# Will this change to a Trainium2 kernel pass its check?

The kernel runs 3 model parts in a row (tinyllama, hgrn, minicpm2) on the 8 cores of one Trainium2 chip. It is written with Tile and Bass and kept as a source tree under src/, which a build step joins into one file. The check builds it, runs it in the instruction-level simulator with the race detector on, and compares the outputs with a reference. The source before the change passes.

## The change

~~~diff
--- a/src/common/arena.py
+++ b/src/common/arena.py
@@ -9,9 +9,15 @@
     "parts": 12288,
     "work": 16512,
 }
-class Bank:
-    def __init__(self, tensor):
-        self.tensor, self.f, self.h = tensor, tensor[:], tensor[:].bitcast(BF16)
+class Placed:
+    def __init__(self, arena, tensor):
+        self.arena, self.tensor, self.name, self.shape = arena, tensor, tensor.name, tensor.shape
+    def __getitem__(self, key):
+        self.arena.touched[self.name] = self
+        return self.tensor[key]
+class Bank(Placed):
+    f = property(lambda self: self[:])
+    h = property(lambda self: self[:].bitcast(BF16))
 class Ring:
     def __init__(self, banks):
         self.left = [(b, ()) for b in banks]
@@ -21,7 +27,7 @@
         self.left.append((bank, marks))
 class Arena:
     def __init__(self, nc, stack):
-        self.nc, self.placed, self.retired = nc, [], {}
+        self.nc, self.touched, self.retired = nc, {}, {}
         pad = -nc.sbuf_base % 32
         base = nc.sbuf_base + pad
         self.slab = stack.enter_context(nc.sbuf_tensor("arena", [128, pad + sum(AREAS.values())], U8))
@@ -29,7 +35,7 @@
         for name, size in AREAS.items():
             self.start[name], self.end[name], self.used[name] = base, base + size, base
             base += size
-        self.banks = [Bank(stack.enter_context(nc.psum_tensor(f"bank{i}", [128, 512], F32))) for i in range(8)]
+        self.banks = [Bank(self, stack.enter_context(nc.psum_tensor(f"bank{i}", [128, 512], F32))) for i in range(8)]
         self.small, self.wide = Ring(self.banks[0:2]), Ring(self.banks[2:8])
     def tile(self, area, name, shape, dtype=BF16, at=None):
         size = (4 if dtype == F32 else 2) * _product(shape[1:])
@@ -37,9 +43,7 @@
         assert offset + size <= self.end[area], f"{name}: {size} bytes at {offset - self.start[area]} of area {area}"
         if at is None:
             self.used[area] = -(-(offset + size) // 32) * 32
-        t = self.nc.alloc_sbuf_tensor_at(name, list(shape), dtype, offset=offset)
-        self.placed.append(t)
-        return t
+        return Placed(self, self.nc.alloc_sbuf_tensor_at(name, list(shape), dtype, offset=offset))
     def retire(self, tensors, marks):
         for t in tensors:
             self.retired[t.name] = [m for m in marks if m]
--- a/src/common/context.py
+++ b/src/common/context.py
@@ -1,4 +1,4 @@
-from contextlib import ExitStack
+from contextlib import ExitStack, contextmanager
 from src.common.arena import Arena
 from src.common.exchange import Exchange
 from src.common.order import Holds, Progress
@@ -7,8 +7,8 @@
         self.tc, self.nc, self.ins, self.outs = tc, tc.nc, ins, outs
         self.stack = ExitStack()
         self.arena = Arena(tc.nc, self.stack)
-        self.hold = Holds()
-        self.pe, self.act, self.dve, self.pool = (Progress(tc, n) for n in ("pe", "act", "dve", "pool"))
+        self.section, self.hold = None, Holds(self)
+        self.pe, self.act, self.dve, self.pool = self.counters = [Progress(self, n) for n in ("pe", "act", "dve", "pool")]
         self.exchange = Exchange(self)
         self.pids = {}
         self.stream = self.consts = self.squared = None
@@ -17,7 +17,18 @@
             self.pids[engine.engine] = engine.partition_id()
         return self.pids[engine.engine]
     def progress(self):
-        return [c.now() for c in (self.pe, self.act, self.dve, self.pool)]
+        return [c.now() for c in self.counters]
+    @contextmanager
+    def critical(self, name):
+        self.section, self.arena.touched, done = name, {}, {}
+        for c in self.counters:
+            c.count = 0
+        with self.tc.tile_critical(name=name, done=done):
+            yield
+            for x in self.arena.touched.values():
+                for m in self.arena.retired.get(x.name, self.progress()):
+                    if m and m.section in (None, name):
+                        done.setdefault((m.sem, m.value), []).append(x.tensor[:])
     def hold_pool(self, *marks):
         self.hold(self.nc.gpsimd, self.pool.now(), *marks)
     def inputs(self, layer):
--- a/src/common/order.py
+++ b/src/common/order.py
@@ -1,23 +1,25 @@
 from collections import namedtuple
-Mark = namedtuple("Mark", "sem value")
+Mark = namedtuple("Mark", "sem value section", defaults=(None,))
 class Progress:
-    def __init__(self, tc, name):
-        self.sem, self.count = tc.alloc_semaphore(name), 0
+    def __init__(self, cx, name):
+        self.cx, self.sem, self.count = cx, cx.tc.alloc_semaphore(name), 0
     def tick(self, inst):
         inst.then_inc(self.sem, 1)
         self.count += 1
-        return Mark(self.sem, self.count)
+        return self.now()
     def now(self):
-        return Mark(self.sem, self.count) if self.count else None
+        return Mark(self.sem, self.count, self.cx.section) if self.count else None
 class Holds:
-    def __init__(self):
-        self.passed = {}
+    def __init__(self, cx):
+        self.cx, self.passed = cx, {}
     def __call__(self, engine, *marks):
         for m in marks:
-            if m is None or self.passed.get((engine.engine, m.sem.name), 0) >= m.value:
+            if m is None or m.section not in (None, self.cx.section):
                 continue
-            engine.wait_ge(m.sem, m.value)
-            self.passed[engine.engine, m.sem.name] = m.value
+            key = engine.engine, m.sem.name, m.section
+            if self.passed.get(key, 0) < m.value:
+                engine.wait_ge(m.sem, m.value)
+                self.passed[key] = m.value
 def run(*stages):
     for s in stages:
         for _ in s:
--- a/src/schedule.py
+++ b/src/schedule.py
@@ -1,6 +1,4 @@
-from collections import defaultdict
 from types import SimpleNamespace
-from concourse.mybir import EngineType
 from src.common.consts import Consts
 from src.common.context import Context
 from src.common.order import pause, run, step, weave
@@ -15,11 +13,17 @@
     cx = Context(tc, ins, outs)
     with cx.stack:
         t, h, m = states(cx)
-        done = {}
-        with tc.tile_critical(name="layers", done=done):
-            body(cx, t, h, m)
-            finished(cx, done, h, m)
-        stores(cx, h, m)
+        with cx.critical("prompt"):
+            prompt(cx, t, h, m)
+        with cx.critical("recurrence"):
+            recurrence(cx, t, h, m)
+        store_y0(cx, h)
+        with cx.critical("decode_attention"):
+            decode_attention(cx, h, m)
+        store_y1(cx, h)
+        with cx.critical("decode_feed_forward"):
+            decode_feed_forward(cx, m)
+        cx.nc.sync.dma_start(out=outs[2][:, :], in_=m.p.y2all[:].rearrange("p c n -> p (c n)"))
 def states(cx):
     t, h, m = SimpleNamespace(), SimpleNamespace(), SimpleNamespace()
     ti, hi, mi = cx.inputs("tinyllama"), cx.inputs("hgrn"), cx.inputs("minicpm2")
@@ -43,7 +47,7 @@
     h.y0all, h.y0T, h.y0, h.trailed, h.done, h.gate_free = t.y0all, t.y0T, t.y0, [None, None], [None, None], [None, None]
     m.keys = {}
     return t, h, m
-def body(cx, t, h, m):
+def prompt(cx, t, h, m):
     three = range(3)
     t.vectors.clear()
     cx.stream.advance()
@@ -55,12 +59,12 @@
     for i in three:
         t_entry.entry(cx, t, i)
     t_weights.shape_rotary(cx, t.p)
-    projects, attends, outputs, x1s, ins, outs, y0s = ([f(cx, t, i) for i in three] for f in (t_project.project, t_attend.attend, t_output.output, t_output.finish, t_in.ffn_in, t_out.ffn_out, t_out.finish))
     t.own.load()
     t_weights.own_columns(cx, t.p)
     t.vectors.load(t.vectors.cleared)
     h_weights.bias(cx, h.p)
     m_weights.rotary(cx, m.p)
+    projects, attends, outputs, x1s, ins, outs, t.ends = ([f(cx, t, i) for i in three] for f in (t_project.project, t_attend.attend, t_output.output, t_output.finish, t_in.ffn_in, t_out.ffn_out, t_out.finish))
     warm(cx, 8, t.p.hT[0][:, 0:4, :].rearrange("p k t -> p (k t)"), *t.hT[0])
     step(*projects[:2])
     run(projects[0])
@@ -84,44 +88,44 @@
     m_weights.shape_rotary(cx, m.p)
     run(ins[2])
     run(outs[0], outs[1])
-    step(y0s[0])
-    weave(outs[2], y0s[0])
-    step(y0s[1])
-    h.glu_done = t.glu_done
-    h.trail_free = [t.down[2]]
+    step(t.ends[0])
+    weave(outs[2], t.ends[0])
+    run(t.ends[1])
+def recurrence(cx, t, h, m):
+    three = range(3)
+    h.glu_done, h.trail_free = t.glu_done, [t.down[2]]
     h_gates.join_columns(cx, h)
-    gates, h_x1s, h_ins = ([f(cx, h, i) for i in three] for f in (h_gates.gates, h_output.finish, h_in.ffn_in))
+    gates, x1s, ins = ([f(cx, h, i) for i in three] for f in (h_gates.gates, h_output.finish, h_in.ffn_in))
     part = cx.exchange.ends("part")
-    weave(gates[0], y0s[1])
-    step(y0s[2])
-    weave(gates[1], y0s[2])
-    h.msg_free = cx.exchange.ends("y0")
-    h.flow_free = [t.y0[2]]
+    run(gates[0])
+    step(t.ends[2])
+    weave(gates[1], t.ends[2])
+    h.msg_free, h.flow_free = cx.exchange.ends("y0"), [t.y0[2]]
     run(h_output.output(cx, h, 0, 0, *part))
     run(h_output.output(cx, h, 1, 1, *part))
     run(gates[2])
-    step(h_x1s[0])
-    weave(h_output.output(cx, h, 2, 0, *cx.exchange.ends("s0")), h_x1s[0])
-    step(h_x1s[1])
-    weave(h_ins[0], h_x1s[1])
-    step(h_x1s[2])
-    weave(h_out.ffn_out(cx, h, 0, 1, *cx.exchange.ends("s1")), h_x1s[2])
-    run(h_ins[1])
+    step(x1s[0])
+    weave(h_output.output(cx, h, 2, 0, *cx.exchange.ends("s0")), x1s[0])
+    step(x1s[1])
+    weave(ins[0], x1s[1])
+    step(x1s[2])
+    weave(h_out.ffn_out(cx, h, 0, 1, *cx.exchange.ends("s1")), x1s[2])
+    run(ins[1])
     run(h_out.ffn_out(cx, h, 1, 0, *cx.exchange.ends("s2")))
     h_out.finish(cx, h, 0)
-    run(h_ins[2])
+    run(ins[2])
     h_out.send_rows(cx, h, 0)
-    cx.arena.retire([*t.p.mixed, *t.p.x1all, t.p.wide_junk, *h.p.y0T, *h.p.x1all], cx.progress())
     run(h_out.ffn_out(cx, h, 2, 1, *cx.exchange.ends("half0")))
-    m.hidden_free = cx.pe.now()
-    cx.stream.free("wd2", m.hidden_free)
+    cx.stream.free("wd2", cx.pe.now())
+    for i in three:
+        cx.arena.retire([h.p.y0all[i]], [h.y0all[i]])
+def decode_attention(cx, h, m):
     keys = m_cache.turn_keys(cx, m)
     for _ in range(5):
         step(keys)
     h_out.finish(cx, h, 1)
     h_out.finish(cx, h, 2)
-    m.y1 = h.y1[2]
-    m.early_free = [h.x1[2]]
+    m.y1, m.early_free, m.hidden_free = h.y1[2], [h.x1[2]], cx.pe.now()
     m_entry.entry(cx, m)
     m.seen["x"] = m.xall
     m_project.clear_queries(cx, m)
@@ -131,24 +135,21 @@
     m_project.project(cx, m)
     m_scores.scores(cx, m)
     m_values.values(cx, m)
+    for i in range(3):
+        cx.arena.retire([h.p.y1all[i]], [h.y1all[i]])
+def decode_feed_forward(cx, m):
     m_output.output(cx, m)
     m_ffn.ffn_in(cx, m)
     m_ffn.ffn_out(cx, m)
     cx.exchange.finish()
-def finished(cx, done, h, m):
-    for x, mark in [(h.p.y0all[i], h.y0all[i]) for i in range(3)] + [(h.p.y1all[i], h.y1all[i]) for i in range(3)] + [(m.p.y2all, m.y2all)]:
-        cx.arena.retire([x], [mark])
-    for x in [*cx.arena.placed, *(b.tensor for b in cx.arena.banks)]:
-        for mark in cx.arena.retired.get(x.name, cx.progress()):
-            done.setdefault((mark.sem, mark.value), []).append(x[:])
-def stores(cx, h, m):
-    nc, outs = cx.nc, cx.outs
-    with cx.tc.manual_schedule(engines={EngineType.SP}):
-        for i in range(3):
-            y0 = outs[0][128 * i : 128 * i + 128, :]
-            nc.sync.dma_start(out=y0[:, 0:NEXT_D].rearrange("t (c n) -> t c n", c=8), in_=h.p.y0all[i][:, :, 0:NEXT])
-            nc.sync.dma_start(out=y0[:, NEXT_D:].rearrange("t (c n) -> t c n", c=8), in_=h.p.y0all[i][:, :, NEXT:])
-        for i in range(3):
-            nc.sync.dma_start(out=outs[1][128 * i : 128 * i + 128, :], in_=h.p.y1all[i][:].rearrange("p c n -> p (c n)"))
-        nc.sync.dma_start(out=outs[2][:, :], in_=m.p.y2all[:].rearrange("p c n -> p (c n)"))
+    cx.arena.retire([m.p.y2all], [m.y2all])
+def store_y0(cx, h):
+    nc, out = cx.nc, cx.outs[0]
+    for i in range(3):
+        rows = out[128 * i : 128 * i + 128, :]
+        nc.sync.dma_start(out=rows[:, 0:NEXT_D].rearrange("t (c n) -> t c n", c=8), in_=h.p.y0all[i][:, :, 0:NEXT])
+        nc.sync.dma_start(out=rows[:, NEXT_D:].rearrange("t (c n) -> t c n", c=8), in_=h.p.y0all[i][:, :, NEXT:])
+def store_y1(cx, h):
+    for i in range(3):
+        cx.nc.sync.dma_start(out=cx.outs[1][128 * i : 128 * i + 128, :], in_=h.p.y1all[i][:].rearrange("p c n -> p (c n)"))
 
~~~

## Review

The change splits one critical section named layers into four, resets the Progress counts at each, and skips marks whose section is another one. Question for the documentation: where does it describe tile_critical, its done argument and the semaphores used inside a body, especially across two sections?

~~~text
$ grep -rnE 'tile_critical|done=' docs
(library or docs, not printed)
~~~

The docs search points to 02-tile.md lines 118 to 160 for critical sections. Question: how do done values count at entry, and what is required of the listed tensors, waits and semaphores?

~~~text
$ cat -n docs/trainium-docs/programming-models/02-tile.md | sed -n '112,172p'
(library or docs, not printed)
~~~

The docs (02-tile.md, sections with `done=`) showed that listed values count from section entry, that Tile holds each instruction inside a section back until prior work on the tensors it accesses is over, that later code which depends on what the section did with a listed tile waits for that tile's value, and that the build halts where Tile can tell by counting that a body falls short of the largest listed value. Question: which instructions increment the exchange's in and out semaphores, and who waits for them?

~~~text
$ cat -n src/common/exchange.py | sed -n '1,60p'
1	from src.common.order import Mark
2	from src.common.types import F32, I32
3	class Exchange:
4	    ARRIVALS = 16
5	    def __init__(self, cx):
6	        self.cx, self.sent = cx, []
7	    def gather(self, name, every, mine, *after):
8	        return self._send(name, every, mine, after, repeat="R p f -> S p R f")
9	    def scatter(self, name, every, mine, *after):
10	        return self._send(name, every, mine, after, rearrange="R p (S f) -> S p R f")
11	    def _send(self, name, every, mine, after, **pattern):
12	        cx, pool = self.cx, self.cx.nc.gpsimd
13	        arrived, done = (cx.tc.alloc_semaphore(f"{name}_{end}") for end in ("in", "out"))
14	        cx.hold(pool, *after)
15	        pool.remote_dma_broadcast_einops(every.bitcast(I32), mine.bitcast(I32), remote_sem=arrived, local_sem=done, **pattern)
16	        end = Mark(done, pool.remote_dma_broadcast_local_sem_inc)
17	        self.sent.append((name, end))
18	        return Mark(arrived, self.ARRIVALS)
19	    def open(self):
20	        cx, t = self.cx, self.cx.consts.minus_half
21	        every = cx.arena.tile("const", "hello", [128, 8, 1], F32)
22	        self.opened = self.gather("hello", every[:], t[:], cx.consts.half_ready)
23	    def ends(self, *kinds):
24	        return [end for name, end in self.sent if name.startswith(kinds)]
25	    def finish(self):
26	        self.cx.hold(self.cx.nc.gpsimd, self.opened, *self.ends(""))
~~~

Question for all of src/: where are exchange marks made, waited for and given on as y0all, y1all, y2all, trail_free, msg_free, flow_free or ends?

~~~text
$ grep -rnE 'exchange\.|y0all|y1all|y2all|msg_free|flow_free|trail_free' src
src/minicpm2/output.py:18:    s.x1all = cx.exchange.gather("x13", p.xall[1][:], p.xm[1][:], end, stat)
src/minicpm2/values.py:34:    s.mixall = cx.exchange.gather("mix3", p.mixall[:], p.mix[:].rearrange("p g i c -> p (g i c)"), end)
src/minicpm2/plan.py:13:    p.y2all = tile("parts", "y2all", [N, 8, OWN], at=1536)
src/minicpm2/ffn.py:28:    s.hall = cx.exchange.gather("hid3", p.hall[:], p.hT[:], end)
src/minicpm2/ffn.py:38:    s.y2all = cx.exchange.gather("y2", p.y2all[:], p.y2[:], end)
src/minicpm2/entry.py:24:    s.xall = cx.exchange.gather("x3", p.xall[0][:], p.xm[0][:], end, stat)
src/schedule.py:39:    for s, names in ((t, "r hT projected turned v qkT p_read pT_read attended mixT mixed x1 x1_turned hid parts down y0 y0all"), (h, "s x1 x1_turned hid y1 y1all")):
src/schedule.py:43:    h.y0all, h.y0T, h.y0, h.trailed, h.done, h.gate_free = t.y0all, t.y0T, t.y0, [None, None], [None, None], [None, None]
src/schedule.py:53:    cx.exchange.open()
src/schedule.py:91:    h.trail_free = [t.down[2]]
src/schedule.py:94:    part = cx.exchange.ends("part")
src/schedule.py:98:    h.msg_free = cx.exchange.ends("y0")
src/schedule.py:99:    h.flow_free = [t.y0[2]]
src/schedule.py:104:    weave(h_output.output(cx, h, 2, 0, *cx.exchange.ends("s0")), h_x1s[0])
src/schedule.py:108:    weave(h_out.ffn_out(cx, h, 0, 1, *cx.exchange.ends("s1")), h_x1s[2])
src/schedule.py:110:    run(h_out.ffn_out(cx, h, 1, 0, *cx.exchange.ends("s2")))
src/schedule.py:115:    run(h_out.ffn_out(cx, h, 2, 1, *cx.exchange.ends("half0")))
src/schedule.py:137:    cx.exchange.finish()
src/schedule.py:139:    for x, mark in [(h.p.y0all[i], h.y0all[i]) for i in range(3)] + [(h.p.y1all[i], h.y1all[i]) for i in range(3)] + [(m.p.y2all, m.y2all)]:
src/schedule.py:149:            nc.sync.dma_start(out=y0[:, 0:NEXT_D].rearrange("t (c n) -> t c n", c=8), in_=h.p.y0all[i][:, :, 0:NEXT])
src/schedule.py:150:            nc.sync.dma_start(out=y0[:, NEXT_D:].rearrange("t (c n) -> t c n", c=8), in_=h.p.y0all[i][:, :, NEXT:])
src/schedule.py:152:            nc.sync.dma_start(out=outs[1][128 * i : 128 * i + 128, :], in_=h.p.y1all[i][:].rearrange("p c n -> p (c n)"))
src/schedule.py:153:        nc.sync.dma_start(out=outs[2][:, :], in_=m.p.y2all[:].rearrange("p c n -> p (c n)"))
src/common/reduce.py:26:    return cx.exchange.scatter(name, every[:], stage[:].rearrange("p c n -> p (c n)"), *ends)
src/tinyllama/ffn_out.py:12:    s.parts[i] = yield from send_partial(cx, f"part{i}", p.stage[slot], p.parts[i], groups_of(NEXT, REST), hid, rows, here, s.hid[i], s.attended[2], *cx.exchange.ends("mix"))
src/tinyllama/ffn_out.py:26:    s.y0T[i] = cx.exchange.gather(f"y0t{i}", s.next.y0T[i][:], p.y0m[i][:], out, stat)
src/tinyllama/ffn_out.py:27:    s.y0all[i] = cx.exchange.gather(f"y0r{i}", s.next.y0all[i][:], y[:])
src/tinyllama/output.py:10:    s.mixed[i] = yield from send_partial(cx, f"mix{i}", p.stage[i % 2], p.mixed[i], groups_of(NEXT, REST), lhs, [w[:, k, :] for k in range(2)], here, s.mixT[i], *cx.exchange.ends(f"mix{i - 2}"))
src/tinyllama/output.py:25:    s.x1all[i] = cx.exchange.gather(f"x1{i}", p.x1all[i][:], p.x1m[i][:], end, stat)
src/hgrn/ffn_out.py:16:    s.y1all[i] = cx.exchange.gather(f"y1r{i}", s.p.y1all[i][:], s.p.y1[i][:], s.y1[i])
src/hgrn/gates.py:64:    cx.hold(nc.vector, feed, s.trailed[h], *(s.trail_free if i == 0 else ()))
src/hgrn/output.py:15:    cx.hold_pool(s.y0[i], p.b_o_in, *s.flow_free)
src/hgrn/output.py:19:            cx.hold_pool(*s.msg_free)
src/hgrn/output.py:28:    cx.hold(nc.scalar, *s.msg_free)
src/hgrn/output.py:32:    s.x1all[i] = cx.exchange.gather(f"x1_2{i}", p.x1all[i][:], p.x1m[i][:], end, stat, s.x1m_clear)
src/hgrn/plan.py:9:    p.y0all = [tile("mix", f"y0all{i}", [128, 8, 256], at=4096 * i) for i in three]
src/hgrn/plan.py:13:    p.y1all = [tile("entry", f"y1all{i}", [128, 8, 192], at=3072 * i) for i in three]
~~~

The lines showed that y0all marks are exchange arrivals made at tinyllama/ffn_out.py:27. The open hazard: y0all[0] and y0all[1] may be sent in prompt but retired only at the end of recurrence. Question: does finish send y0r in its last step, and what holds it?

~~~text
$ cat -n src/tinyllama/ffn_out.py | sed -n '1,40p'
1	from src.common.norm import squares
2	from src.common.pipes import turn_out
3	from src.common.reduce import add_parts, groups_of, send_partial
4	from src.common.types import ALU, F32
5	from src.tinyllama.config import HALF, NEXT, REST, T, WHOLE
6	def ffn_out(cx, s, i):
7	    p = s.p
8	    w, here = cx.stream.get("wd")
9	    hid = [p.hid[i][:, T * k : T * k + T] for k in range(WHOLE)] + [p.hid[i][0:HALF, T * WHOLE : T * WHOLE + T]]
10	    rows = [w[:, k, :] for k in range(WHOLE)] + [w[0:HALF, WHOLE, :]]
11	    slot = (2, 0, 1)[i]
12	    s.parts[i] = yield from send_partial(cx, f"part{i}", p.stage[slot], p.parts[i], groups_of(NEXT, REST), hid, rows, here, s.hid[i], s.attended[2], *cx.exchange.ends("mix"))
13	    s.down[i] = cx.pe.now()
14	    if i == 2:
15	        cx.stream.free("wd", s.down[i])
16	def finish(cx, s, i):
17	    nc, p = cx.nc, s.p
18	    bank, m = add_parts(cx, p.parts[i], slice(0, T), s.parts[i])
19	    y = p.y0[i]
20	    cx.hold(nc.vector, m, s.x1[i])
21	    s.y0[i] = end = cx.dve.tick(nc.vector.tensor_tensor(y[:], bank.f[:, 0:256], p.x1[:, i, :], ALU.add))
22	    cx.arena.wide.give(bank, end)
23	    yield
24	    out = turn_out(cx, y, 256, p.y0m[i], s.vectors.col("h_g_a", 2), end, s.vectors.ready)
25	    stat = squares(cx, p.junk[:, 0:NEXT], y[:, 0:NEXT], p.y0m[i][:].bitcast(F32)[:, 128:129], end)
26	    s.y0T[i] = cx.exchange.gather(f"y0t{i}", s.next.y0T[i][:], p.y0m[i][:], out, stat)
27	    s.y0all[i] = cx.exchange.gather(f"y0r{i}", s.next.y0all[i][:], y[:])
~~~

The arrivals of y1r0, y1r1 and y1r2 are made at hgrn/ffn_out.py:16, and the change runs finish for 0 in recurrence but retires y1all[0] in decode_attention. Question: does finish contain any wait for the arrival of y1r0, and what orders send_rows?

~~~text
$ cat -n src/hgrn/ffn_out.py | sed -n '1,60p'
1	from src.common.reduce import add_parts, groups_of, send_partial
2	from src.common.types import ALU
3	from src.hgrn.config import BLOCKS, OWN, T
4	def ffn_out(cx, s, i, slot, *free):
5	    p = s.p
6	    w, here = cx.stream.get("wd2")
7	    hid = [p.hid[i][:, T * k : T * k + T] for k in range(BLOCKS)]
8	    s.parts[i] = yield from send_partial(cx, f"half{i}", p.stage[slot], p.parts[i], groups_of(OWN), hid, [w[:, k, :] for k in range(BLOCKS)], here, s.hid[i], *free)
9	def finish(cx, s, i):
10	    nc, p = cx.nc, s.p
11	    bank, m = add_parts(cx, p.parts[i], slice(0, T), s.parts[i])
12	    cx.hold(nc.vector, m, s.x1[i])
13	    s.y1[i] = cx.dve.tick(nc.vector.tensor_tensor(p.y1[i][:], bank.f[:, 0:OWN], p.x1[:, i, :], ALU.add))
14	    cx.arena.wide.give(bank, s.y1[i])
15	def send_rows(cx, s, i):
16	    s.y1all[i] = cx.exchange.gather(f"y1r{i}", s.p.y1all[i][:], s.p.y1[i][:], s.y1[i])
~~~

hgrn/output.py lines 15 to 32 use msg_free, the local ends of the y0 sends, before gathering x1_2. Question: does a later message of each core follow the finish of its y0r sends?

~~~text
$ cat -n src/hgrn/output.py | sed -n '1,50p'
1	from src.common.norm import squares
2	from src.common.pipes import turn_out
3	from src.common.reduce import add_parts, groups_of, send_partial
4	from src.common.types import ALU, F32
5	from src.hgrn.config import HALF, OWN, T
6	def output(cx, s, i, slot, *free):
7	    p = s.p
8	    w, here = cx.stream.get("wo2")
9	    lhs = [p.sm[i][:, 0:T], p.sm[i][0:HALF, T : 2 * T]]
10	    s.mixed[i] = yield from send_partial(cx, f"s{i}", p.stage[slot], p.mixed[i], groups_of(OWN), lhs, [w[:, 0, :], w[0:HALF, 1, :]], here, *s.s[i], *free)
11	    if i == 2:
12	        cx.stream.free("wo2", cx.pe.now())
13	def finish(cx, s, i):
14	    nc, p = cx.nc, s.p
15	    cx.hold_pool(s.y0[i], p.b_o_in, *s.flow_free)
16	    res = cx.pool.tick(nc.gpsimd.tensor_tensor(p.res[:, i, :], p.y0[i][:, 0:OWN], p.b_o[:], ALU.add))
17	    if i == 0:
18	        for t in range(3):
19	            cx.hold_pool(*s.msg_free)
20	            s.x1m_clear = cx.pool.tick(nc.gpsimd.memset(p.x1m[t][64:128, T : 2 * T], 0.0))
21	    bank, m = add_parts(cx, p.mixed[i], slice(0, T), s.mixed[i])
22	    xb = p.xb[i % 2]
23	    cx.hold(nc.vector, m, res, s.x1_turned.get(i - 2))
24	    b = cx.dve.tick(nc.vector.tensor_tensor(xb[:], bank.f[:, 0:OWN], p.res[:, i, :], ALU.add))
25	    s.x1[i] = cx.dve.tick(nc.vector.tensor_tensor(p.x1[:, i, :], bank.f[:, 0:OWN], p.res[:, i, :], ALU.add))
26	    cx.arena.wide.give(bank, s.x1[i])
27	    yield
28	    cx.hold(nc.scalar, *s.msg_free)
29	    end = turn_out(cx, xb, OWN, p.x1m[i], s.vectors.col("h_g_m", 2), b)
30	    s.x1_turned[i] = cx.pe.now()
31	    stat = squares(cx, p.junk[:, 0:OWN], p.x1[:, i, :], p.x1m[i][:].bitcast(F32)[:, 128:129], s.x1[i])
32	    s.x1all[i] = cx.exchange.gather(f"x1_2{i}", p.x1all[i][:], p.x1m[i][:], end, stat, s.x1m_clear)
~~~

The order helpers decide how far step, weave and run carry a generator, and so in which section a send falls. Question: do run and weave finish their generators, and do hold and tick skip or repeat anything else?

~~~text
$ cat -n src/common/order.py | sed -n '1,50p'
1	from collections import namedtuple
2	Mark = namedtuple("Mark", "sem value")
3	class Progress:
4	    def __init__(self, tc, name):
5	        self.sem, self.count = tc.alloc_semaphore(name), 0
6	    def tick(self, inst):
7	        inst.then_inc(self.sem, 1)
8	        self.count += 1
9	        return Mark(self.sem, self.count)
10	    def now(self):
11	        return Mark(self.sem, self.count) if self.count else None
12	class Holds:
13	    def __init__(self):
14	        self.passed = {}
15	    def __call__(self, engine, *marks):
16	        for m in marks:
17	            if m is None or self.passed.get((engine.engine, m.sem.name), 0) >= m.value:
18	                continue
19	            engine.wait_ge(m.sem, m.value)
20	            self.passed[engine.engine, m.sem.name] = m.value
21	def run(*stages):
22	    for s in stages:
23	        for _ in s:
24	            pass
25	def step(*stages):
26	    for s in stages:
27	        next(s, None)
28	def pause(gaps):
29	    for _ in range(gaps):
30	        yield
31	def weave(main, *others):
32	    left = list(others)
33	    for _ in main:
34	        while left:
35	            if next(left[0], left) is left:
36	                left.pop(0)
37	                continue
38	            break
39	    run(*left)
~~~

Those lines showed y0r0 and y0r1 sent in prompt, no hold on a y0r or y1r arrival in either finish, and run and weave exhausting generators. Question: where do send_rows for 1 and 2 and other sends stand in decode_attention's unchanged lines, relative to y1r0?

~~~text
$ cat -n src/schedule.py | sed -n '80,154p'
80	    t_in.join_columns(cx, t)
81	    weave(ins[0], x1s[1], pause(5), x1s[2])
82	    run(ins[1])
83	    h_weights.forget_bias(cx, h)
84	    m_weights.shape_rotary(cx, m.p)
85	    run(ins[2])
86	    run(outs[0], outs[1])
87	    step(y0s[0])
88	    weave(outs[2], y0s[0])
89	    step(y0s[1])
90	    h.glu_done = t.glu_done
91	    h.trail_free = [t.down[2]]
92	    h_gates.join_columns(cx, h)
93	    gates, h_x1s, h_ins = ([f(cx, h, i) for i in three] for f in (h_gates.gates, h_output.finish, h_in.ffn_in))
94	    part = cx.exchange.ends("part")
95	    weave(gates[0], y0s[1])
96	    step(y0s[2])
97	    weave(gates[1], y0s[2])
98	    h.msg_free = cx.exchange.ends("y0")
99	    h.flow_free = [t.y0[2]]
100	    run(h_output.output(cx, h, 0, 0, *part))
101	    run(h_output.output(cx, h, 1, 1, *part))
102	    run(gates[2])
103	    step(h_x1s[0])
104	    weave(h_output.output(cx, h, 2, 0, *cx.exchange.ends("s0")), h_x1s[0])
105	    step(h_x1s[1])
106	    weave(h_ins[0], h_x1s[1])
107	    step(h_x1s[2])
108	    weave(h_out.ffn_out(cx, h, 0, 1, *cx.exchange.ends("s1")), h_x1s[2])
109	    run(h_ins[1])
110	    run(h_out.ffn_out(cx, h, 1, 0, *cx.exchange.ends("s2")))
111	    h_out.finish(cx, h, 0)
112	    run(h_ins[2])
113	    h_out.send_rows(cx, h, 0)
114	    cx.arena.retire([*t.p.mixed, *t.p.x1all, t.p.wide_junk, *h.p.y0T, *h.p.x1all], cx.progress())
115	    run(h_out.ffn_out(cx, h, 2, 1, *cx.exchange.ends("half0")))
116	    m.hidden_free = cx.pe.now()
117	    cx.stream.free("wd2", m.hidden_free)
118	    keys = m_cache.turn_keys(cx, m)
119	    for _ in range(5):
120	        step(keys)
121	    h_out.finish(cx, h, 1)
122	    h_out.finish(cx, h, 2)
123	    m.y1 = h.y1[2]
124	    m.early_free = [h.x1[2]]
125	    m_entry.entry(cx, m)
126	    m.seen["x"] = m.xall
127	    m_project.clear_queries(cx, m)
128	    run(keys)
129	    h_out.send_rows(cx, h, 1)
130	    h_out.send_rows(cx, h, 2)
131	    m_project.project(cx, m)
132	    m_scores.scores(cx, m)
133	    m_values.values(cx, m)
134	    m_output.output(cx, m)
135	    m_ffn.ffn_in(cx, m)
136	    m_ffn.ffn_out(cx, m)
137	    cx.exchange.finish()
138	def finished(cx, done, h, m):
139	    for x, mark in [(h.p.y0all[i], h.y0all[i]) for i in range(3)] + [(h.p.y1all[i], h.y1all[i]) for i in range(3)] + [(m.p.y2all, m.y2all)]:
140	        cx.arena.retire([x], [mark])
141	    for x in [*cx.arena.placed, *(b.tensor for b in cx.arena.banks)]:
142	        for mark in cx.arena.retired.get(x.name, cx.progress()):
143	            done.setdefault((mark.sem, mark.value), []).append(x[:])
144	def stores(cx, h, m):
145	    nc, outs = cx.nc, cx.outs
146	    with cx.tc.manual_schedule(engines={EngineType.SP}):
147	        for i in range(3):
148	            y0 = outs[0][128 * i : 128 * i + 128, :]
149	            nc.sync.dma_start(out=y0[:, 0:NEXT_D].rearrange("t (c n) -> t c n", c=8), in_=h.p.y0all[i][:, :, 0:NEXT])
150	            nc.sync.dma_start(out=y0[:, NEXT_D:].rearrange("t (c n) -> t c n", c=8), in_=h.p.y0all[i][:, :, NEXT:])
151	        for i in range(3):
152	            nc.sync.dma_start(out=outs[1][128 * i : 128 * i + 128, :], in_=h.p.y1all[i][:].rearrange("p c n -> p (c n)"))
153	        nc.sync.dma_start(out=outs[2][:, :], in_=m.p.y2all[:].rearrange("p c n -> p (c n)"))
~~~

The schedule shows send_rows(0) at line 113 in the recurrence part and rows 1 and 2 at 129 and 130, and no hold on a y1r0 arrival there. Question: where do the stubs or the Tile notes describe the remote broadcast's completion and the ordering of sends?

~~~text
$ grep -rnE 'local_sem (is|counts|reaches|rises|fires|incremen)|remote_sem (is|counts|reaches|rises|fires|incremen)|def remote_dma_broadcast_einops|def remote_dma_broadcast_local_sem_inc|[Ss]ends? .*(overtake|in order|arrive)' lib/concourse
(library or docs, not printed)
~~~

Question: does the entry of minicpm2 hold on any end of the y1r0 send before it gathers x3?

~~~text
$ cat -n src/minicpm2/entry.py | sed -n '1,40p'
1	from src.common.norm import squares
2	from src.common.types import ACT, F32
3	from src.minicpm2.config import FIRST, HALF, N, OWN
4	def entry(cx, s):
5	    nc, p = cx.nc, s.p
6	    gains = s.vectors.col("m_g_a", 2)
7	    y, pick = p.y1[2], cx.consts.eye[:, FIRST : FIRST + N]
8	    (rows, free_rows), (cols, free_cols) = cx.arena.wide.take(), cx.arena.small.take()
9	    cx.hold(nc.tensor, s.y1, *free_rows, *free_cols)
10	    nc.tensor.matmul(cols.f[:, 0:N], y[:, 0:128], pick, start=True, stop=True)
11	    m = cx.pe.tick(nc.tensor.matmul(cols.f[0:HALF, N : 2 * N], y[:, 128:OWN], pick, start=True, stop=True))
12	    r = cx.pe.tick(nc.tensor.matmul(rows.f[0:N, 0:OWN], pick, y[:], start=True, stop=True))
13	    for x in p.xm:
14	        cx.hold_pool(*s.early_free)
15	        clear = cx.pool.tick(nc.gpsimd.memset(x[:], 0.0))
16	    cx.hold(nc.scalar, m, clear)
17	    cx.act.tick(nc.scalar.activation(p.xm[0][:, 0:N], cols.f[:, 0:N], ACT.Copy, scale=gains[:, 0:1]))
18	    end = cx.act.tick(nc.scalar.activation(p.xm[0][0:HALF, N : 2 * N], cols.f[0:HALF, N : 2 * N], ACT.Copy, scale=gains[0:HALF, 1:2]))
19	    cx.arena.small.give(cols, end)
20	    cx.hold(nc.vector, r, *s.early_free)
21	    s.res = cx.dve.tick(nc.vector.tensor_copy(p.res[:], rows.f[0:N, 0:OWN]))
22	    cx.arena.wide.give(rows, s.res)
23	    stat = squares(cx, p.junk[0:N, 0:OWN], p.res[:], p.xm[0][0:N].bitcast(F32)[:, N : N + 1], s.res)
24	    s.xall = cx.exchange.gather("x3", p.xall[0][:], p.xm[0][:], end, stat)
~~~

Entry gathers x3 without a hold on a y1r mark; msg_free holds ends of the y0 sends, not of the y1r sends. The search in lib pointed to tile.py from line 952 for the context's own send. Question: what does its text on broadcasts say of the signal of a transfer?

~~~text
$ cat -n lib/concourse/tile.py | sed -n '612,690p'
(library or docs, not printed)
~~~

The tile.py text describes local_sem for the sends of a collective; race detector queue order was not shown. The arrivals of y0r0, y0r1 and y1r0 stay the hazard of most weight. Question: does the check report an unordered access to y0all or y1all?

## Verdict

1. The change splits the section layers into four, restarts the counts and lists only tiles touched in the section that closes.
2. Before, finished() retired y0all, y1all and y2all with their exchange arrivals before the section closed, so each store waited for remote writes.
3. The grep of y0all shows one send, tinyllama/ffn_out.py:27. The ends of 0 and 1 now run in prompt, but retire comes at the end of recurrence. Prompt therefore lists y0all[0] and y0all[1] with pe, act, dve and pool counts; recurrence touches y0all[2] alone.
4. Likewise send_rows(0) runs in recurrence while y1all[0] is retired in decode_attention, which touches y1all[1] and y1all[2].
5. The stores of these three tiles keep no wait on y0r0_in, y0r1_in or y1r0_in. For y0, msg_free in hgrn/output.py:28 makes x1_2 follow the local ends, but those are marks on the out semaphores, not on the arrivals (exchange.py:13-18). For y1r0, entry.py gathers x3 without such a hold.
6. Skipped marks of past sections: likely covered by Tile. Open: left-out tiles, a REBASE per section, queue order of sends as the detector sees it.
7. Weightiest: remote writes against the store reads, a data race.

Forecast: data race.

## The check

~~~text
tile_stack_tinyllama_hgrn_minicpm2.py: 44 modules, 1459 lines
E   concourse.bass_interp.WorkerRaceCondition: Worker process crashed during simulation: 1 (exit code 1), 2 (exit code 1), 3 (exit code 1), 4 (exit code 1), 5 (exit code 1), 6 (exit code 1), 7 (exit code 1)
E   Worker 1 raised bass_rust.RaceCondition: Multi-core race on timed_kernel/y0all0_194: prior op issued by core 0, current op issued by core 0 (detected on core 0)
E   READ(timed_kernel/y0all0_194) without proper synchronization with prior op WRITE(timed_kernel/y0all0_194) that updates y0r0_in to 2, but this READ only waited on y0r0_in >= 0. The current op is SDMA packets on HWDGE queue of SP (qSPDynamicHW) engines 0,1,2,3,4,5,6,7,8,9,10,11,12,13,14,15 (#92 on engine 0).
E   Prior Instruction I-1951 :  PL RemoteDMABroadcastHostgenTriggerAnt out=[dt.int32@timed_kernel/y0all0_194_set:[[1024, 128], [1, 1024]]] in=[dt.int32@timed_kernel/y0_0_161_set:[[128, 128], [1, 128]]] contiguous_bytes=512 remote_sem=149 remote_sem_name=y0r0_in local_sem_update=SyncUpdate(sync_type='semaphore', id=150, ant_name='y0r0_out', update_mode='sem-add-imm', update_value=16, update_reg=None) src_stride_d=0 src_stride_i=262144 src_stride_j=0 dst_stride_s=512 dst_stride_i=262144 dst_stride_j=0 dim_i=128 dim_j=1 dst_shared=False cce=0 cce_dtype=0 replica_group_size=8 port_peer_only=False  layer=timed_kernel
E   Current Instruction I-3088 :  SP DMACopy wait:S[pe]>=134 out=[dt.bfloat16@out_0_set:[[2048, 128], [192, 8], [1, 192]]] in=[dt.bfloat16@timed_kernel/y0all0_194_set:[[2048, 128], [256, 8], [1, 192]]] queue=qSPDynamicHW mode=Copy oob_is_err=True cce_op=AluOpType.bypass single_packet=False ant_dge_precooked=True  update:S[DMAHW0_88]+=16 layer=timed_kernel
E   Prior WRITE AP: PhysicalAccessPattern(ap=[[1024, 128], [1, 128]], offset=0, dtype=dt.int32, dynamic_ap_info=None, memref='timed_kernel/y0all0_194', memsetref='timed_kernel/y0all0_194_set', shape_register=None, bass_ap=None)
E   Current READ AP: PhysicalAccessPattern(ap=[[2048, 128], [256, 8], [1, 192]], offset=0, dtype=dt.bfloat16, dynamic_ap_info=None, memref='timed_kernel/y0all0_194', memsetref='timed_kernel/y0all0_194_set', shape_register=None, bass_ap=None)
E   Shadow view of prior WRITE:391
E   Shadow view of current READ:1083
E   Prior Instruction Traceback:
E     File "test_sim_stack_tinyllama_hgrn_minicpm2.py", line 1161, in test_tile_stack_tinyllama_hgrn_minicpm2
E       _rtest()
E     File "test_sim_stack_tinyllama_hgrn_minicpm2.py", line 867, in test_tile_stack_tinyllama_hgrn_minicpm2
E       _ret = tile_stack_tinyllama_hgrn_minicpm2_kernel(tc, ins, outs)
E     File "src/main.py:6, in tile_stack_tinyllama_hgrn_minicpm2_kernel
E       schedule__build(tc, ins, outs)
E     File "src/schedule.py:17, in schedule__build
E       schedule__prompt(cx, t, h, m)
E     File "src/schedule.py:92, in schedule__prompt
E       common_order__weave(outs[2], t.ends[0])
E     File "src/common/order.py:37, in common_order__weave
E       if next(left[0], left) is left:
E     File "src/tinyllama/ffn_out.py:27, in tinyllama_ffn_out__finish
E       s.y0all[i] = cx.exchange.gather(f"y0r{i}", s.next.y0all[i][:], y[:])
E     File "src/common/exchange.py:8, in gather
E       return self._send(name, every, mine, after, repeat="R p f -> S p R f")
E     File "src/common/exchange.py:15, in _send
E       pool.remote_dma_broadcast_einops(every.bitcast(common_types__I32), mine.bitcast(common_types__I32), remote_sem=arrived, local_sem=done, **pattern)
E     File "concourse/bass.py", line 830, in remote_dma_broadcast_einops
E   Current Instruction Traceback:
E     File "test_sim_stack_tinyllama_hgrn_minicpm2.py", line 1161, in test_tile_stack_tinyllama_hgrn_minicpm2
E       _rtest()
E     File "test_sim_stack_tinyllama_hgrn_minicpm2.py", line 867, in test_tile_stack_tinyllama_hgrn_minicpm2
E       _ret = tile_stack_tinyllama_hgrn_minicpm2_kernel(tc, ins, outs)
E     File "src/main.py:6, in tile_stack_tinyllama_hgrn_minicpm2_kernel
E       schedule__build(tc, ins, outs)
E     File "src/schedule.py:20, in schedule__build
E       schedule__store_y0(cx, h)
E     File "src/schedule.py:150, in schedule__store_y0
E       nc.sync.dma_start(out=rows[:, 0:tinyllama_config__NEXT_D].rearrange("t (c n) -> t c n", c=8), in_=h.p.y0all[i][:, :, 0:tinyllama_config__NEXT])
E   caused by RuntimeError: in instruction I-3088: OpDebugInfo(OpDebugInfoData { op_name: None, tensorizer_id: None, filename: Some("tile_stack_tinyllama_hgrn_minicpm2.py"), lineno: Some(1434), bass_funcname: Some("schedule__store_y0"), kernel_name: Some("test_tile_stack_tinyllama_hgrn_minicpm2:timed_kernel"), 
E   (The other workers' errors are in this exception's `raised`, and on stderr.)
1 failed
~~~

## Finding the cause

The run settled the question: the read of y0all0 in the first store waits on pe at 134 but on y0r0_in at 0, so a data race. Question: does check.log name other tiles, warnings about drains, or other workers' races beside y0all0?

~~~text
$ grep -rnE 'without proper synch|[Ww]arn|drain|done=|Multi-core race|SemaphoreRace' check.log
33:bass_rust.RaceCondition: Multi-core race on timed_kernel/y0all0_194: prior op issued by core 2, current op issued by core 2 (detected on core 2)
99:bass_rust.RaceCondition: Multi-core race on timed_kernel/y0all0_194: prior op issued by core 3, current op issued by core 3 (detected on core 3)
165:bass_rust.RaceCondition: Multi-core race on timed_kernel/y0all0_194: prior op issued by core 1, current op issued by core 1 (detected on core 1)
231:bass_rust.RaceCondition: Multi-core race on timed_kernel/y0all0_194: prior op issued by core 6, current op issued by core 6 (detected on core 6)
297:bass_rust.RaceCondition: Multi-core race on timed_kernel/y0all0_194: prior op issued by core 5, current op issued by core 5 (detected on core 5)
363:bass_rust.RaceCondition: Multi-core race on timed_kernel/y0all0_194: prior op issued by core 4, current op issued by core 4 (detected on core 4)
429:bass_rust.RaceCondition: Multi-core race on timed_kernel/y0all0_194: prior op issued by core 0, current op issued by core 0 (detected on core 0)
492:E   Worker 1 raised bass_rust.RaceCondition: Multi-core race on timed_kernel/y0all0_194: prior op issued by core 0, current op issued by core 0 (detected on core 0)
493:E   READ(timed_kernel/y0all0_194) without proper synchronization with prior op WRITE(timed_kernel/y0all0_194) that updates y0r0_in to 2, but this READ only waited on y0r0_in >= 0. The current op is SDMA packets on HWDGE queue of SP (qSPDynamicHW) engines 0,1,2,3,4,5,6,7,8,9,10,11,12,13,14,15 (#92 on engine 0).
~~~

The same run left it unseen whether later stores race too. Question: in the changed source, which lines touch y0all or y1all, and does each retire stand in the section of its send?

~~~text
$ grep -rnE 'y0all|y1all|def (prompt|recurrence|decode_attention|decode_feed_forward)|send_rows|run\(t\.ends|t\.ends\[2\]|critical\(' src
src/schedule.py:16:        with cx.critical("prompt"):
src/schedule.py:18:        with cx.critical("recurrence"):
src/schedule.py:21:        with cx.critical("decode_attention"):
src/schedule.py:24:        with cx.critical("decode_feed_forward"):
src/schedule.py:43:    for s, names in ((t, "r hT projected turned v qkT p_read pT_read attended mixT mixed x1 x1_turned hid parts down y0 y0all"), (h, "s x1 x1_turned hid y1 y1all")):
src/schedule.py:47:    h.y0all, h.y0T, h.y0, h.trailed, h.done, h.gate_free = t.y0all, t.y0T, t.y0, [None, None], [None, None], [None, None]
src/schedule.py:50:def prompt(cx, t, h, m):
src/schedule.py:93:    run(t.ends[1])
src/schedule.py:94:def recurrence(cx, t, h, m):
src/schedule.py:101:    step(t.ends[2])
src/schedule.py:102:    weave(gates[1], t.ends[2])
src/schedule.py:117:    h_out.send_rows(cx, h, 0)
src/schedule.py:121:        cx.arena.retire([h.p.y0all[i]], [h.y0all[i]])
src/schedule.py:122:def decode_attention(cx, h, m):
src/schedule.py:133:    h_out.send_rows(cx, h, 1)
src/schedule.py:134:    h_out.send_rows(cx, h, 2)
src/schedule.py:139:        cx.arena.retire([h.p.y1all[i]], [h.y1all[i]])
src/schedule.py:140:def decode_feed_forward(cx, m):
src/schedule.py:150:        nc.sync.dma_start(out=rows[:, 0:NEXT_D].rearrange("t (c n) -> t c n", c=8), in_=h.p.y0all[i][:, :, 0:NEXT])
src/schedule.py:151:        nc.sync.dma_start(out=rows[:, NEXT_D:].rearrange("t (c n) -> t c n", c=8), in_=h.p.y0all[i][:, :, NEXT:])
src/schedule.py:154:        cx.nc.sync.dma_start(out=cx.outs[1][128 * i : 128 * i + 128, :], in_=h.p.y1all[i][:].rearrange("p c n -> p (c n)"))
src/common/context.py:22:    def critical(self, name):
src/common/context.py:26:        with self.tc.tile_critical(name=name, done=done):
src/tinyllama/ffn_out.py:27:    s.y0all[i] = cx.exchange.gather(f"y0r{i}", s.next.y0all[i][:], y[:])
src/hgrn/ffn_out.py:15:def send_rows(cx, s, i):
src/hgrn/ffn_out.py:16:    s.y1all[i] = cx.exchange.gather(f"y1r{i}", s.p.y1all[i][:], s.p.y1[i][:], s.y1[i])
src/hgrn/plan.py:9:    p.y0all = [tile("mix", f"y0all{i}", [128, 8, 256], at=4096 * i) for i in three]
src/hgrn/plan.py:13:    p.y1all = [tile("entry", f"y1all{i}", [128, 8, 192], at=3072 * i) for i in three]
~~~

Views that bypass Placed in a later section are the other open point. Question: which lines of plan files and shared sources keep a sliced access pattern in an attribute of p, s or self?

~~~text
$ grep -rnE '(p|s|self)\.[a-z_0-9A-Z]+(\[[a-z0-9]+\])? = [^(]*\[[^]]*:' src
(nothing)
~~~

The log showed a race on y0all0 reported on seven cores, with no drain warning; the source showed sends at lines 93 and 117 and retires in later sections at 121 and 139. The view pattern found nothing, which proves little. Question: does the kernel pass once each output tile is retired in the section of its send?

The first store, I-3088, reads y0all0 after pe reaches 134, with no order behind the write of the gather y0r0: on worker 1 that write takes y0r0_in to 2 and the read waited for 0. The gather at tinyllama/ffn_out.py:27 runs in prompt, whose end in Context.critical finds no retired mark for y0all0 and lists it with progress(), which holds no arrival. The added retire at schedule.py:121 comes at the end of recurrence, where y0all0 is no longer touched, so its mark y0r0_in at 16 enters no done dict. The same holds for y0all1, sent by line 93, and for y1all0, sent by send_rows in line 117 and retired at line 139 in decode_attention. These placements of retire in the change set it off.

~~~diff
--- a/src/schedule.py
+++ b/src/schedule.py
@@ -91,6 +91,8 @@
     step(t.ends[0])
     weave(outs[2], t.ends[0])
     run(t.ends[1])
+    for i in range(2):
+        cx.arena.retire([h.p.y0all[i]], [h.y0all[i]])
 def recurrence(cx, t, h, m):
     three = range(3)
     h.glu_done, h.trail_free = t.glu_done, [t.down[2]]
@@ -117,8 +119,8 @@
     h_out.send_rows(cx, h, 0)
     run(h_out.ffn_out(cx, h, 2, 1, *cx.exchange.ends("half0")))
     cx.stream.free("wd2", cx.pe.now())
-    for i in three:
-        cx.arena.retire([h.p.y0all[i]], [h.y0all[i]])
+    cx.arena.retire([h.p.y0all[2]], [h.y0all[2]])
+    cx.arena.retire([h.p.y1all[0]], [h.y1all[0]])
 def decode_attention(cx, h, m):
     keys = m_cache.turn_keys(cx, m)
     for _ in range(5):
@@ -135,7 +137,7 @@
     m_project.project(cx, m)
     m_scores.scores(cx, m)
     m_values.values(cx, m)
-    for i in range(3):
+    for i in range(1, 3):
         cx.arena.retire([h.p.y1all[i]], [h.y1all[i]])
 def decode_feed_forward(cx, m):
     m_output.output(cx, m)
~~~

The stores of y0all0, y0all1 and y1all0 likely wait for 16 arrivals each, so the reported race disappears and the check likely passes. What remains open is a second fault behind the first, such as a wait lost on a tile handed from one section to the next.

~~~text
tile_stack_tinyllama_hgrn_minicpm2.py: 44 modules, 1461 lines
Relative error of output 0 in the simulator: 4.346e-03
Relative error of output 1 in the simulator: 6.054e-03
Relative error of output 2 in the simulator: 5.971e-03
1 passed
~~~

The fix was run again with one part left out at a time (lines of the changed kernel):
- src/schedule.py:94: needed; without it: E   concourse.bass_interp.WorkerRaceCondition: Worker process crashed during simulation: 1 (exit code 1), 4 (exit code 1), 8 (exit code 1)
- src/schedule.py:120: needed; without it: E   concourse.bass_interp.WorkerRaceCondition: Worker process crashed during simulation: 1 (exit code 1), 2 (exit code 1), 3 (exit code 1), 4 (exit code 1), 5 (exit code 1), 6 (exit code 1), 7 (exit c
- src/schedule.py:138: not needed, the check passes without it.

What is left of the fix, which passes:

~~~diff
--- a/src/schedule.py
+++ b/src/schedule.py
@@ -91,6 +91,8 @@
     step(t.ends[0])
     weave(outs[2], t.ends[0])
     run(t.ends[1])
+    for i in range(2):
+        cx.arena.retire([h.p.y0all[i]], [h.y0all[i]])
 def recurrence(cx, t, h, m):
     three = range(3)
     h.glu_done, h.trail_free = t.glu_done, [t.down[2]]
@@ -117,8 +119,8 @@
     h_out.send_rows(cx, h, 0)
     run(h_out.ffn_out(cx, h, 2, 1, *cx.exchange.ends("half0")))
     cx.stream.free("wd2", cx.pe.now())
-    for i in three:
-        cx.arena.retire([h.p.y0all[i]], [h.y0all[i]])
+    cx.arena.retire([h.p.y0all[2]], [h.y0all[2]])
+    cx.arena.retire([h.p.y1all[0]], [h.y1all[0]])
 def decode_attention(cx, h, m):
     keys = m_cache.turn_keys(cx, m)
     for _ in range(5):
~~~

## Why

In the changed source the gather of y0all0 (src/tinyllama/ffn_out.py:27) runs in prompt, but src/schedule.py retired it at the end of recurrence. When prompt closed, critical in src/common/context.py found no retired mark and listed the tile with the progress counts, without y0r0_in. On worker 1 the store's read waited for pe at 134 but for y0r0_in at 0: RaceCondition. Retiring y0all0 and y0all1 in prompt and y1all0 in recurrence gave a pass. Without the edit at line 120 only y1all0's retire is missing; without that at 94, those of y0all0 and y0all1 in prompt: both gave WorkerRaceCondition, naming no tile, so y0all1 is not isolated. In the versions that passed, each stored tile's arrival mark was retired before the section holding its send closed; in the first that failed, y0all0's was retired after.

Read before the verdict: docs/trainium-docs/programming-models/02-tile.md:112-172, src/common/exchange.py:1-60, src/tinyllama/ffn_out.py:1-40, src/hgrn/ffn_out.py:1-60, src/hgrn/output.py:1-50, src/common/order.py:1-50, src/schedule.py:80-154, src/minicpm2/entry.py:1-40, lib/concourse/tile.py:612-690.
